# Will this change to a Trainium2 kernel pass its check?

The kernel runs 3 model parts in a row (vith, stable3, phimoe) on the 8 cores of one Trainium2 chip. It is written with Tile and Bass and kept as a source tree under src/, which a build step joins into one file. The check builds it, runs it in the instruction-level simulator with the race detector on, and compares the outputs with a reference. The source before the change passes.

## The change

~~~diff
--- a/src/vith/norm2.py
+++ b/src/vith/norm2.py
@@ -58,17 +58,19 @@
         (range(4, 8), k.dve, s.d_free, s.d_full, d, k.pd[d % 2]),
         (range(8, 10), k.dve, s.d_free, s.d_full, d + 1, k.pd[(d + 1) % 2]),
     ):
-        ps = blocks(slot, len(js), 256)
         pe.wait_ge(free, max(n - 1, 0))
-        for i in range(2):
-            op = flip(k, ps[:, :, i * 128 : i * 128 + 128], T.h2r[:, i], slice(0, 128), js, 10)
+        for x, j in enumerate(js):
+            for i in range(2):
+                lo = x % 2 * 256 + i * 128
+                op = pe.matmul(slot[:, x // 2, lo : lo + 128], T.h2r[:, i, j::10], T.eye[:], start=True, stop=True)
         op.then_inc(full, 1)
         eng.wait_ge(full, n + 1)
         for x, j in enumerate(js):
+            ps = slot[:, x // 2, x % 2 * 256 : x % 2 * 256 + 256]
             if eng is k.act:
-                op = eng.activation(out[:, j], ps[:, x], FN.Identity, scale=col(k, "g_m", j), bias=col(k, "b_m", j))
+                op = eng.activation(out[:, j], ps, FN.Identity, scale=col(k, "g_m", j), bias=col(k, "b_m", j))
             else:
-                op = eng.tensor_scalar(out[:, j], ps[:, x], col(k, "g_m", j), col(k, "b_m", j), OP.mult, OP.add)
+                op = eng.tensor_scalar(out[:, j], ps, col(k, "g_m", j), col(k, "b_m", j), OP.mult, OP.add)
         op.then_inc(free, 1)
     return a + 1, d + 2
 
--- a/src/vith/order.py
+++ b/src/vith/order.py
@@ -135,11 +135,15 @@
     a, d = norm2.columns(k, 6, a, d)
     norm2.send(k, a, d)
     norm2.add_bias(k, 6)
-    warm.keep_d(k, d, k.t.raw3[:, 0, 0].rearrange("p j c -> p (j c)")[:, :512], 12)
+    some = k.t.raw3[:, 0, 0].rearrange("p j c -> p (j c)")[:, :512]
+    warm.keep_d(k, d, some, 12)
     warm.table(k, FN.Gelu_apprx_tanh)
     for j in range(4, 6):
         weights.combine(k, j)
-    return norm2.first_columns(k, a, d)
+    a, d = norm2.first_columns(k, a, d)
+    for _ in range(3):
+        k.pe.matmul(k.pa[a % 2][:, 0, :], k.t.eye[:], some, start=True, stop=True)
+    return a, d
 def fold(k, g, d):
     d = finish.fold_group(k, g, d)
     finish.give_credit(k, g, d)
~~~

## Review

The first hunk of the diff lies in src/vith/norm2.py near line 58 and replaces flip over blocks with single matmuls. What does the surrounding function do, and which waits guard the slots?

~~~text
$ cat -n src/vith/norm2.py | sed -n '1,80p'
1	from src.common import norm
2	from src.common.consts import col
3	from src.common.exchange import GAIN, push
4	from src.common.flip import blocks, flip
5	from src.common.stream import N
6	from src.common.types import FN, OP
7	from src.vith.config import GROUPS
8	ROWS = slice(0, 96)
9	def part(k, n, cols, after_d):
10	    k.dve.wait_ge(k.s.d_free, after_d)
11	    return norm.part(k, n, k.t.x1[:], ROWS, 1280, range(cols.start // 320, cols.stop // 320))
12	def rows(k, n, last):
13	    norm.root(k, n, ROWS, last)
14	    norm.center(k, n, k.t.x1[:], ROWS, k.t.h2[:])
15	def add_bias(k, n):
16	    s, T, pool = k.s, k.t, k.pool
17	    pool.wait_ge(s.ld[N["b_down"] % 16], 16 * (N["b_down"] // 16 + 1))
18	    pool.wait_ge(s.n_xn, n + 1)
19	    pool.tensor_tensor(T.x1[:], T.x1[:], T.b_down[:], OP.add).then_inc(s.xo, 1)
20	def columns(k, n, a, d):
21	    s, T, pe = k.s, k.t, k.pe
22	    pe.wait_ge(s.n_xn, n + 1)
23	    halves = blocks(k.pa[a % 2], 4, 96), blocks(k.pd[d % 2], 6, 96)
24	    pe.wait_ge(s.a_free, max(a - 1, 0))
25	    flip(k, halves[0], T.h2[:], ROWS, range(4), 10).then_inc(s.a_full, 1)
26	    pe.wait_ge(s.d_free, max(d - 1, 0))
27	    flip(k, halves[1], T.h2[:], ROWS, range(4, 10), 10).then_inc(s.d_full, 1)
28	    k.act.wait_ge(s.colf, 2)
29	    k.act.wait_ge(s.a_full, a + 1)
30	    k.dve.wait_ge(s.d_full, d + 1)
31	    for j in range(10):
32	        ps = (halves[0][:, j] if j < 4 else halves[1][:, j - 4]).rearrange("p (u i q) -> p u i q", u=3, i=2)
33	        if j < 4:
34	            op = k.act.activation(T.h2T[:, :, j], ps, FN.Identity, scale=col(k, "g_m", j), bias=col(k, "b_m", j))
35	        else:
36	            op = k.dve.tensor_scalar(T.h2T[:, :, j], ps, col(k, "g_m", j), col(k, "b_m", j), OP.mult, OP.add)
37	        if j in (3, 9):
38	            op.then_inc((s.a_free, s.d_free)[j == 9], 1)
39	    return a + 1, d + 1
40	def send_first(k, n):
41	    u = GROUPS[0]
42	    k.pool.wait_ge(k.s.n_xn, n + 1)
43	    push(k, k.t.h2r[:], k.t.h2[32 * u : 32 * u + 32, :], k.s.r_h20, k.s.t_h2, repeat="R (i p) n -> S (R p) i n", sizes={"i": 2})
44	def send(k, after_a, after_d):
45	    s, T = k.s, k.t
46	    k.pool.wait_ge(s.a_free, after_a)
47	    k.pool.wait_ge(s.d_free, after_d)
48	    for u, recv in zip(GROUPS[1:], (s.r_h21, s.r_h22)):
49	        push(k, T.all2[:, u], T.h2T[:, u], recv, s.t_h2, repeat="R p j i q -> S p R j i q")
50	def first_group(k):
51	    return k.t.all2[:, GROUPS[0]].rearrange("p r j i q -> p (r j i q)").rearrange("p (j n) -> p j n", j=10)
52	def first_columns(k, a, d):
53	    s, T, pe = k.s, k.t, k.pe
54	    pe.wait_ge(s.r_h20, GAIN)
55	    out = first_group(k)
56	    for js, eng, free, full, n, slot in (
57	        (range(4), k.act, s.a_free, s.a_full, a, k.pa[a % 2]),
58	        (range(4, 8), k.dve, s.d_free, s.d_full, d, k.pd[d % 2]),
59	        (range(8, 10), k.dve, s.d_free, s.d_full, d + 1, k.pd[(d + 1) % 2]),
60	    ):
61	        ps = blocks(slot, len(js), 256)
62	        pe.wait_ge(free, max(n - 1, 0))
63	        for i in range(2):
64	            op = flip(k, ps[:, :, i * 128 : i * 128 + 128], T.h2r[:, i], slice(0, 128), js, 10)
65	        op.then_inc(full, 1)
66	        eng.wait_ge(full, n + 1)
67	        for x, j in enumerate(js):
68	            if eng is k.act:
69	                op = eng.activation(out[:, j], ps[:, x], FN.Identity, scale=col(k, "g_m", j), bias=col(k, "b_m", j))
70	            else:
71	                op = eng.tensor_scalar(out[:, j], ps[:, x], col(k, "g_m", j), col(k, "b_m", j), OP.mult, OP.add)
72	        op.then_inc(free, 1)
73	    return a + 1, d + 2
~~~

The second hunk lies in src/vith/order.py near line 135 and adds three matmuls into k.pa after first_columns. What runs before and after that function, and who uses k.pa next?

~~~text
$ cat -n src/vith/order.py | sed -n '90,169p'
90	    a = value_rows(1, a)
91	    d = scored = attend.row_max(k, 0, 2, d, cols)
92	    for i in range(2, 4):
93	        a = value_rows(i, a)
94	    for n in range(4):
95	        if n < 3:
96	            d = attend.row_max(k, n + 1, 0, d, cols)
97	        d = lifted = attend.lift_part(k, n, d, scored)
98	        if n < 3:
99	            d = attend.row_max(k, n + 1, 1, d, cols)
100	        else:
101	            warm.keep_d(k, d, k.t.qkT[:, 0, :512], 2)
102	        a = attend.weights(k, n, 0, a, lifted)
103	        if n:
104	            d = attend.values(k, n - 1, d, held)
105	            if n == 2:
106	                out_proj.send_mix(k, 0, d)
107	        else:
108	            a = value_rows(4, a)
109	        if n < 3:
110	            d = scored = attend.row_max(k, n + 1, 2, d, cols)
111	        for j in range(1, 3):
112	            a = attend.weights(k, n, j, a, lifted)
113	            if n == 0 and j == 1:
114	                a = value_rows(5, a)
115	        held = a
116	    warm.keep_d(k, d, k.t.qkT[:, 0, :512], 5)
117	    d = attend.values(k, 3, d, held)
118	    return a, d
119	def owner(k, a, d):
120	    out_proj.send_mix(k, 1, d)
121	    warm.keep_d(k, d, k.t.qkT[:, 0, :512], 8)
122	    weights.combine(k, 0)
123	    a, d = out_proj.flip_mix(k, a, d)
124	    warm.keep_d(k, d, k.t.qkT[:, 0, :512], 2)
125	    after = a, d
126	    for j in range(1, 4):
127	        weights.combine(k, j)
128	    for cols in (slice(0, 640), slice(640, 960), slice(960, 1280)):
129	        d = out_proj.project(k, cols, d, *after)
130	        last = norm2.part(k, 6, cols, d)
131	    phimoe_load.first(k, d)
132	    norm2.rows(k, 6, last)
133	    norm2.send_first(k, 6)
134	    a = weights.bias(k, a)
135	    a, d = norm2.columns(k, 6, a, d)
136	    norm2.send(k, a, d)
137	    norm2.add_bias(k, 6)
138	    warm.keep_d(k, d, k.t.raw3[:, 0, 0].rearrange("p j c -> p (j c)")[:, :512], 12)
139	    warm.table(k, FN.Gelu_apprx_tanh)
140	    for j in range(4, 6):
141	        weights.combine(k, j)
142	    return norm2.first_columns(k, a, d)
143	def fold(k, g, d):
144	    d = finish.fold_group(k, g, d)
145	    finish.give_credit(k, g, d)
146	    return d
147	def mlp_groups(k, a, d):
148	    for f in range(HID):
149	        a = mlp.up(k, 0, GROUPS[0], f, a, d)
150	    weights.combine(k, 6)
151	    phimoe_load.middle(k, a)
152	    held = a
153	    for i in range(2):
154	        a, d = mlp.down(k, 0, i, a, d, held)
155	        mlp.send(k, 0, i, a, d)
156	    for f in range(HID):
157	        a = mlp.up(k, 1, GROUPS[1], f, a, d)
158	        if f % 2 == 0:
159	            weights.combine(k, 7 + f // 2)
160	    held = a
161	    sends = []
162	    for i in range(2):
163	        a, d = mlp.down(k, 1, i, a, d, held, None if i else lambda d: fold(k, 0, d))
164	        if i == 0:
165	            finish.norm_group(k, 7, 0, d)
166	        sends.append((i, a, d))
167	    for f in range(HID):
168	        a = mlp.up(k, 2, GROUPS[2], f, a, d)
169	        if f == 0:
~~~

The norm2.py lines showed first_columns waiting for a_free at a-1 and d_free at n-1, and order.py line 142 returning its counts. Following flip and blocks imported at norm2.py line 4: how do they lay out the slot and issue the transposes?

~~~text
$ grep -rnE . src/common/flip.py
1:from src.common.types import BF
2:def blocks(slot, n, width):
3:    return slot[:, 0, : n * width // 2].bitcast(BF).rearrange("p (n w) -> p n w", n=n)
4:def flip(k, out, src, rows, js, n):
5:    for i, j in enumerate(js):
6:        op = k.pe.transpose(out[:, i, :], src[rows, j::n], k.t.eye[rows, rows])
7:    return op
~~~

The order.py lines showed mlp.up as the first later call that receives a, so the new matmuls use the slot it takes. Names from the diff: where are pa, pd, raw3, h2r and eye placed, written and read across src?

~~~text
$ grep -rnE '\b(raw3|h2r)\b|k\.pa\b|(pa|pd|eye|k\.pd) ?=|"(pa|pd|eye)"' src
src/stable3/plan.py:8:    "raw3": (101376, (128, 3, 2, 10, 320), BF, 0, 3),
src/stable3/finish.py:4:    s, T, pe, act, rows, slot = k.s, k.t, k.pe, k.act, slice(32 + 32 * g, 64 + 32 * g), k.pa[a % 2]
src/stable3/weights.py:14:    act.activation(tmp, T.raw3[:, :, 0, j, :], FN.Copy, scale=col(k, "g_s", j)).then_inc(s.cb_a, 1)
src/stable3/weights.py:16:    dve.scalar_tensor_tensor(T.w3[:, j], T.raw3[:, :, 1, j, :], col(k, "g_s", 10 + j), tmp, OP.mult, OP.add).then_inc(s.cb_d, 1)
src/stable3/weights.py:23:    s, T, pe, act, slot = k.s, k.t, k.pe, k.act, k.pa[a % 2]
src/stable3/weights.py:31:            op = pe.matmul(slot[rows, b, :480], T.bcol[:, n, :], T.raw3[:, :, n // 10, n % 10, b * 160 : b * 160 + 160], start=n < 4, stop=n >= 16)
src/stable3/out_proj.py:6:    out = blocks(k.pa[a % 2], 3, 128)
src/stable3/out_proj.py:17:    eng, free, full, ps = ((k.act, s.a_free, s.a_full, k.pa), (k.dve, s.d_free, s.d_full, k.pd))[c % 2]
src/stable3/attend.py:23:    T, ps, n = k.t, k.pa[a % 2], (i + 1) * 128
src/stable3/load.py:14:            load(k, f"{n}{h}", t.raw3[:, i, h], I[f"stable3_w_{n}"][h * 1280 : h * 1280 + 1280, :].rearrange("(p j) n -> p j n", p=128))
src/stable3/qkv.py:28:    slot, parts = k.pa[n % 2], {"qk": (0, 1), "v": (2,)}[part]
src/stable3/qkv.py:67:    out = blocks(k.pa[a % 2], 8, 128)
src/common/arena.py:26:    k.pa, k.pd = ([nc.alloc_psum_tensor(f"{r}{i}", [128, 2, 512], mybir.dt.float32) for i in range(2)] for r in ("pa", "pd"))
src/common/arena.py:28:    return (k.pa[0], k.pd[0], k.pa[1], k.pd[1])[a % 4], max(a - 3, 0)
src/common/sections.py:4:        "qkT P w_o w_up w_down own b_o b_down xo got mix mT h2 h2T x1 all2 h2r hid0 hid1 part0 part1 part2 inbox y0 n1 nT row3 "
src/common/sections.py:5:        "bcol rows4 angles raw3 w3 tmp3 alln hn w_o3 gates gates_f chosen chosen_b count route pick pick_g back gates_all "
src/common/sections.py:16:    return [getattr(k.t, n)[:] for n in TILES[name]] + [p[:] for p in k.pa + k.pd]
src/common/consts.py:4:    "eye": (0, (128, 128), BF, 0, 8),
src/vith/norm2.py:23:    halves = blocks(k.pa[a % 2], 4, 96), blocks(k.pd[d % 2], 6, 96)
src/vith/norm2.py:43:    push(k, k.t.h2r[:], k.t.h2[32 * u : 32 * u + 32, :], k.s.r_h20, k.s.t_h2, repeat="R (i p) n -> S (R p) i n", sizes={"i": 2})
src/vith/norm2.py:57:        (range(4), k.act, s.a_free, s.a_full, a, k.pa[a % 2]),
src/vith/norm2.py:64:            op = flip(k, ps[:, :, i * 128 : i * 128 + 128], T.h2r[:, i], slice(0, 128), js, 10)
src/vith/mlp.py:13:    ps = k.pa[a % 2][:, 0, :256]
src/vith/mlp.py:36:        eng, free, full, n, ring = ((k.act, s.a_free, s.a_full, a, k.pa), (k.dve, s.d_free, s.d_full, d, k.pd))[c]
src/vith/order.py:87:        return qkv.project(k, "v", t, a, 0, lambda k, a: (k.pa[a % 2], max(a - 1, cols)))
src/vith/order.py:138:    warm.keep_d(k, d, k.t.raw3[:, 0, 0].rearrange("p j c -> p (j c)")[:, :512], 12)
src/vith/plan.py:29:    "h2r": (183936, (128, 2, 1280), BF, 2, 3),
src/vith/out_proj.py:21:    halves = blocks(k.pa[a % 2], 5, 96), blocks(k.pd[d % 2], 5, 96)
src/vith/attend.py:19:    T, ps = k.t, k.pa[a % 2]
src/phimoe/experts.py:62:    return ((k.act, s.a_free, s.a_full, a, k.pa[a % 2]), (k.dve, s.d_free, s.d_full, d, k.pd[d % 2]))[q % 2]
src/phimoe/experts.py:78:    s, T, pe, act, slot = k.s, k.t, k.pe, k.act, k.pa[a % 2]
src/phimoe/further.py:7:    T, pa, pd = k.t, k.pa, k.pd
~~~

The diff hunk in order.py repeats the operand of warm.keep_d without its wait. Following warm from there: what do keep_d and table issue on which engines, and do they wait for a_free or only for d_free?

~~~text
$ grep -rnE . src/vith/warm.py
grep: src/vith/warm.py: No such file or directory
~~~

No src/vith/warm.py exists, so keep_d and table were not shown. The raw3 and pa list showed weights.combine on ACT and DVE over raw3. Following the same names: in which file is keep_d defined, and who calls keep_d or table?

~~~text
$ grep -rnE 'def (keep_d|keep|table)|import.*warm|warm\.(keep|table)|k\.pe\.wait|\bkeep\(' src
src/stable3/order.py:1:from src.common import warm
src/stable3/order.py:37:        warm.table(k, FN.Exp)
src/stable3/attend.py:12:    k.pe.wait_ge(k.s.a_free, after_a)
src/stable3/attend.py:24:    k.pe.wait_ge(k.s.d_free, after_d)
src/stable3/qkv.py:68:    k.pe.wait_ge(s.rp, 2 * t + 2)
src/stable3/qkv.py:69:    k.pe.wait_ge(s.a_free, max(a - 1, 0))
src/common/warm.py:2:    k.pe.wait_ge(k.s.cst, 2)
src/common/warm.py:3:    k.pe.wait_ge(k.s.cst_d, 1)
src/common/warm.py:6:def keep_d(k, d, data, count):
src/common/warm.py:7:    k.pe.wait_ge(k.s.d_free, max(d - 1, 0))
src/common/warm.py:10:def table(k, fn):
src/common/softmax.py:8:    k.pe.wait_ge(s.d_free, max(d - 1, 0))
src/common/softmax.py:15:    k.pe.wait_ge(s.d_free, after)
src/common/softmax.py:24:    k.pe.wait_ge(s.a_free, max(a - 1, 0))
src/vith/order.py:1:from src.common import arena, consts, exchange, warm
src/vith/order.py:13:    k.pe.wait_ge(k.s.a_free, free)
src/vith/order.py:26:    warm.table(k, FN.Exp)
src/vith/order.py:101:            warm.keep_d(k, d, k.t.qkT[:, 0, :512], 2)
src/vith/order.py:116:    warm.keep_d(k, d, k.t.qkT[:, 0, :512], 5)
src/vith/order.py:121:    warm.keep_d(k, d, k.t.qkT[:, 0, :512], 8)
src/vith/order.py:124:    warm.keep_d(k, d, k.t.qkT[:, 0, :512], 2)
src/vith/order.py:138:    warm.keep_d(k, d, k.t.raw3[:, 0, 0].rearrange("p j c -> p (j c)")[:, :512], 12)
src/vith/order.py:139:    warm.table(k, FN.Gelu_apprx_tanh)
src/vith/finish.py:10:    k.pe.wait_ge(s.cst_d, 2)
src/vith/finish.py:33:    k.pe.wait_ge(s.n_xn, n + 1)
src/vith/finish.py:34:    k.pe.wait_ge(s.d_free, max(d - 1, 0))
src/vith/attend.py:10:    k.pe.wait_ge(k.s.a_free, after_a)
src/vith/attend.py:21:    k.pe.wait_ge(k.s.d_free, after)
src/vith/qkv.py:23:    k.pe.wait_ge(s.a_free, max(free, after_a))
src/phimoe/experts.py:59:        k.pe.wait_ge(k.s.ld[n % 16], 16 * (n // 16 + 1))
src/phimoe/experts.py:65:    k.pe.wait_ge(s.r_h, GAIN)
src/phimoe/experts.py:68:        k.pe.wait_ge(free, max(n - 1, 0))
src/phimoe/experts.py:97:    k.pe.wait_ge(s.d_free, d)
src/phimoe/experts.py:104:    k.pe.wait_ge(k.s.d_free, d)
src/phimoe/experts.py:107:        k.pe.wait_ge(free, max(n - 1, 0))
src/phimoe/order.py:1:from src.common import warm
src/phimoe/order.py:9:    warm.keep_d(k, d, some(k), 3)
src/phimoe/order.py:20:    warm.keep_d(k, d, some(k), 23)
~~~

The raw3 list held lines of src/stable3/weights.py, and order.py calls weights.bias at line 134 and weights.combine at line 141. Does anything there make PE wait for ACT after norm2.columns, and when are the raw3 columns j read?

~~~text
$ cat -n src/stable3/weights.py | sed -n '1,45p'
1	from src.common.consts import COLS, col
2	from src.common.stream import N
3	from src.common.types import FN, OP
4	def combine(k, j):
5	    s, T, act, dve = k.s, k.t, k.act, k.dve
6	    if j == 0:
7	        act.wait_ge(s.colf, 3)
8	        for n in ("q0", "k0", "v0"):
9	            act.wait_ge(s.ld[N[n] % 16], 16 * (N[n] // 16 + 1))
10	        for n in ("q1", "k1", "v1"):
11	            dve.wait_ge(s.ld[N[n] % 16], 16 * (N[n] // 16 + 1))
12	    act.wait_ge(s.cb_d, max(j - 1, 0))
13	    tmp = T.tmp3[:, j % 2].rearrange("p (s c) -> p s c", s=3)
14	    act.activation(tmp, T.raw3[:, :, 0, j, :], FN.Copy, scale=col(k, "g_s", j)).then_inc(s.cb_a, 1)
15	    dve.wait_ge(s.cb_a, j + 1)
16	    dve.scalar_tensor_tensor(T.w3[:, j], T.raw3[:, :, 1, j, :], col(k, "g_s", 10 + j), tmp, OP.mult, OP.add).then_inc(s.cb_d, 1)
17	def bias_columns(k):
18	    n = N["b_s"]
19	    k.dve.wait_ge(k.s.ld[n % 16], 16 * (n // 16 + 1))
20	    lo = COLS["b_s"][0]
21	    k.dve.tensor_copy(k.t.bcol[:, :, 0], k.t.cols[:, lo : lo + 20])
22	def bias(k, a):
23	    s, T, pe, act, slot = k.s, k.t, k.pe, k.act, k.pa[a % 2]
24	    pe.wait_ge(s.colf, 3)
25	    for n in ("q0", "q1", "k0", "k1", "v0", "v1"):
26	        pe.wait_ge(s.ld[N[n] % 16], 16 * (N[n] // 16 + 1))
27	    pe.wait_ge(s.a_free, max(a - 1, 0))
28	    for b in range(2):
29	        for n in range(20):
30	            rows = slice(32 * (n % 4), 32 * (n % 4) + 32)
31	            op = pe.matmul(slot[rows, b, :480], T.bcol[:, n, :], T.raw3[:, :, n // 10, n % 10, b * 160 : b * 160 + 160], start=n < 4, stop=n >= 16)
32	    op.then_inc(s.a_full, 1)
33	    act.wait_ge(s.a_full, a + 1)
34	    act.copy(T.row3[:], slot[:, :, :480]).then_inc(s.a_free, 1)
35	    return a + 1
~~~

The list showed mlp.py line 13 taking k.pa at a % 2 for the first 256 columns, the slot of the new matmuls. Which wait precedes its first matmul, and does it start each bank anew?

~~~text
$ cat -n src/vith/mlp.py | sed -n '1,60p'
1	from src.common.consts import col
2	from src.common.exchange import GAIN, SENT, scatter_tile
3	from src.common.stream import N
4	from src.common.types import FN
5	from src.vith.config import HID, KT
6	from src.vith.norm2 import first_group
7	def hidden(k, g):
8	    return (k.t.hid0, k.t.hid1)[g % 2]
9	def part(k, m):
10	    return ((k.t.part0[:], k.s.t_p0), (k.t.part1[:], k.s.t_p1), (k.t.part2[:], k.s.t_p2))[m % 3]
11	def up(k, g, u, f, a, d):
12	    s, T, pe = k.s, k.t, k.pe
13	    ps = k.pa[a % 2][:, 0, :256]
14	    if f == 0:
15	        if g:
16	            pe.wait_ge((s.r_h21, s.r_h22)[g - 1], GAIN)
17	        pe.wait_ge(s.ld[N["w_up"] % 16], 16 * (N["w_up"] // 16 + 1))
18	    pe.wait_ge(s.a_free, max(a - 1, 0))
19	    for j in range(KT):
20	        if g == f == 0 and j in (0, 4, 8):
21	            pe.wait_ge((s.a_free, s.d_free)[j > 0], (a, d - 1, d)[j // 4])
22	        tokens = T.all2[:, u, :, j].rearrange("p r i q -> p i r q") if g else first_group(k)[:, j]
23	        op = pe.matmul(ps, T.w_up[:, j, f::HID], tokens, start=j == 0, stop=j == KT - 1)
24	    op.then_inc(s.a_full, 1)
25	    k.act.wait_ge(s.a_full, a + 1)
26	    k.act.activation(hidden(k, g)[:, f, :], ps, FN.Gelu_apprx_tanh, bias=col(k, "b_up", f)).then_inc(s.a_free, 1)
27	    return a + 1
28	def down(k, g, i, a, d, after_a, between=None):
29	    s, T, pe = k.s, k.t, k.pe
30	    m = 2 * g + i
31	    room, sent = part(k, m)
32	    pe.wait_ge(s.ld[N["w_down"] % 16], 16 * (N["w_down"] // 16 + 1))
33	    for c in range(2):
34	        if c and between:
35	            d = between(d)
36	        eng, free, full, n, ring = ((k.act, s.a_free, s.a_full, a, k.pa), (k.dve, s.d_free, s.d_full, d, k.pd))[c]
37	        ps = ring[n % 2]
38	        pe.wait_ge(free, max(n - 1, 0))
39	        for h in range(2):
40	            lo = c * 640 + h * 320
41	            for f in range(HID):
42	                if c == h == 0:
43	                    pe.wait_ge(s.a_free, after_a - HID + 1 + f)
44	                op = pe.matmul(ps[:, h, :320], hidden(k, g)[:, f, i * 128 : i * 128 + 128], T.w_down[:, f, lo : lo + 320], start=f == 0, stop=f == HID - 1)
45	        op.then_inc(full, 1)
46	        eng.wait_ge(full, n + 1)
47	        if m >= 3:
48	            eng.wait_ge(sent, SENT * (m // 3))
49	        out = room[:, c * 640 : c * 640 + 640].rearrange("p (h n) -> p h n", h=2)
50	        (eng.copy if eng is k.act else eng.tensor_copy)(out, ps[:, :, :320]).then_inc(free, 1)
51	    return a + 1, d + 1
52	def send(k, g, i, after_a, after_d):
53	    s = k.s
54	    room, sent = part(k, 2 * g + i)
55	    if g == 2 and i == 0:
56	        k.pool.wait_ge(s.cr0, GAIN)
57	    k.pool.wait_ge(s.a_free, after_a)
58	    k.pool.wait_ge(s.d_free, after_d)
59	    scatter_tile(k, k.t.inbox[:, 1 - g % 2, i], room, (s.r_in0, s.r_in1)[g % 2], sent)
~~~

The grep placed keep_d at src/common/warm.py line 6 with a d_free wait at d-1; weights.py combine puts no wait on PE, and mlp.py line 18 waits for a_free only after the new matmuls. Which slot does keep_d write, and what orders it?

~~~text
$ cat -n src/common/warm.py | sed -n '1,20p'
1	def start(k, count):
2	    k.pe.wait_ge(k.s.cst, 2)
3	    k.pe.wait_ge(k.s.cst_d, 1)
4	    for _ in range(count):
5	        k.pe.matmul(k.pd[1][:, 0, :128], k.t.eye[:], k.t.eye[:], start=True, stop=True)
6	def keep_d(k, d, data, count):
7	    k.pe.wait_ge(k.s.d_free, max(d - 1, 0))
8	    for _ in range(count):
9	        k.pe.matmul(k.pd[d % 2][:, 0, :], k.t.eye[:], data, start=True, stop=True)
10	def table(k, fn):
11	    k.act.wait_ge(k.s.cst_d, 1)
12	    k.act.activation(k.t.mv[:, 0, 7:8], k.t.eps[:, 0:1], fn)
~~~

The weights.py lines showed raw3 read by combine, with no PE wait. From phimoe_load.first and middle in order.py lines 131 and 151: what waits precede the loads?

~~~text
$ grep -rnE . src/phimoe/load.py
1:import concourse.bass as bass
2:from src.common.exchange import GAIN, SENT
3:from src.common.stream import load
4:from src.phimoe import experts
5:from src.phimoe.config import PIECES
6:from src.phimoe.plan import FIRST
7:from src.vith.load import column
8:def early(k):
9:    column(k, "g_p", k.ins["phimoe_g_m"])
10:    column(k, "b_p", k.ins["phimoe_b_m"])
11:    gates = k.ins["phimoe_gates"].rearrange("(i p) x -> p i x", p=128)
12:    load(k, "gates", k.t.gates[:], gates[:, :, bass.ds(k.pid * 2, 2)])
13:    load(k, "gates_all", k.t.gates_all[:], gates)
14:def piece(k, n, x, i, window):
15:    T, m = k.t, 16 // PIECES
16:    w = k.ins[f"phimoe_w_{n}"][x].rearrange("(p j) n -> p j n", p=128)[:, m * i : m * i + m]
17:    load(k, f"{n}{x}{i}", experts.block(k, n, x, slice(m * i, m * i + m)), w, window=window)
18:def first(k, after_d):
19:    k.sp.wait_ge(k.s.d_full, after_d)
20:    for n, name in enumerate(FIRST):
21:        if n == 1:
22:            k.sp.wait_ge(k.s.r_h22, GAIN)
23:        piece(k, "gate", int(name[4]), int(name[5]), 16 if n < 1 else 3)
24:def middle(k, after_a):
25:    k.sp.wait_ge(k.s.a_free, after_a)
26:    k.sp.wait_ge(k.s.cb_d, 10)
27:    k.sp.wait_ge(k.s.r_in0, 2 * GAIN)
28:    for i in range(PIECES - 2, PIECES):
29:        piece(k, "gate", 1, i, 3)
30:    for i in range(2):
31:        for x in range(2):
32:            piece(k, "up", x, i, 3)
33:def middle_b(k):
34:    k.sp.wait_ge(k.s.r_n1, GAIN)
35:    for i in range(2, PIECES):
36:        for x in range(2):
37:            piece(k, "up", x, i, 3)
38:def late_b(k, after_d):
39:    t, w = k.t, k.ins["phimoe_w_down"]
40:    for sem in (k.s.t_p1, k.s.t_p2, k.s.t_q1):
(54 lines in all)
~~~

The norm2.py line 54 wait is on r_h20, and lines 42 to 43 send its data before columns. Who raises a_free and r_h20 in src/vith and src/common, and could any of them put ACT's columns reads before PE?

~~~text
$ grep -rnE 'r_h20|GAIN =|then_inc\(s\.(a_free|d_free|n_xn)|\.a_free|all_engine_barrier|TileContext' src
src/stable3/finish.py:6:    pe.wait_ge(s.a_free, max(a - 1, 0))
src/stable3/finish.py:15:    op.then_inc(s.a_free, 1)
src/stable3/finish.py:18:    k.pool.wait_ge(k.s.a_free, after_a)
src/stable3/finish.py:21:    k.pool.wait_ge(k.s.a_free, after_a)
src/stable3/finish.py:25:    k.pool.wait_ge(k.s.a_free, after_a)
src/stable3/weights.py:27:    pe.wait_ge(s.a_free, max(a - 1, 0))
src/stable3/weights.py:34:    act.copy(T.row3[:], slot[:, :, :480]).then_inc(s.a_free, 1)
src/stable3/out_proj.py:8:    pe.wait_ge(s.a_free, max(a - 1, 0))
src/stable3/out_proj.py:13:    k.act.copy(T.mT3[:, i % 2], out).then_inc(s.a_free, 1)
src/stable3/out_proj.py:17:    eng, free, full, ps = ((k.act, s.a_free, s.a_full, k.pa), (k.dve, s.d_free, s.d_full, k.pd))[c % 2]
src/stable3/out_proj.py:20:        pe.wait_ge(s.a_free, after_a)
src/stable3/out_proj.py:43:    k.pool.wait_ge(s.a_free, after_a)
src/stable3/attend.py:12:    k.pe.wait_ge(k.s.a_free, after_a)
src/stable3/attend.py:35:    pe.wait_ge(s.a_free, after_a)
src/stable3/qkv.py:32:        pe.wait_ge(s.a_free, max(n - 1, 0))
src/stable3/qkv.py:46:        act.copy(T.v3[:, t, :, :80], heads[:, 0]).then_inc(s.a_free, 1)
src/stable3/qkv.py:51:        act.copy(rest[:, :, :, 20:80], heads[:, :, :, 20:]).then_inc(s.a_free, 1)
src/stable3/qkv.py:58:    dve.wait_ge(s.a_free, after_a)
src/stable3/qkv.py:69:    k.pe.wait_ge(s.a_free, max(a - 1, 0))
src/stable3/qkv.py:74:    k.act.copy(T.qkT3[:, :, t * 128 : t * 128 + 128], out).then_inc(s.a_free, 1)
src/common/sections.py:21:    return {use: tiles(k, name) for use in ((k.s.a_full, a), (k.s.a_free, a), (k.s.d_full, d), (k.s.d_free, d))}
src/common/fold.py:18:    op.then_inc(s.d_free, 1)
src/common/exchange.py:2:GAIN = 16
src/common/exchange.py:3:PAIR_GAIN = 32
src/common/sems.py:14:    "r_mix", "r_h20", "r_h21", "r_h22",
src/common/softmax.py:11:    k.dve.tensor_reduce(out, scores, axis, OP.max, negate=True).then_inc(s.d_free, 1)
src/common/softmax.py:20:    k.dve.tensor_copy(out, moved).then_inc(s.d_free, 1)
src/common/softmax.py:24:    k.pe.wait_ge(s.a_free, max(a - 1, 0))
src/common/softmax.py:29:    op.then_inc(s.a_free, 1)
src/common/softmax.py:37:    dve.tensor_tensor(out, sums[:, :, :80], r.unsqueeze(2).to_broadcast([128, count, 80]), OP.mult).then_inc(s.d_free, 1)
src/vith/norm2.py:24:    pe.wait_ge(s.a_free, max(a - 1, 0))
src/vith/norm2.py:38:            op.then_inc((s.a_free, s.d_free)[j == 9], 1)
src/vith/norm2.py:43:    push(k, k.t.h2r[:], k.t.h2[32 * u : 32 * u + 32, :], k.s.r_h20, k.s.t_h2, repeat="R (i p) n -> S (R p) i n", sizes={"i": 2})
src/vith/norm2.py:46:    k.pool.wait_ge(s.a_free, after_a)
src/vith/norm2.py:54:    pe.wait_ge(s.r_h20, GAIN)
src/vith/norm2.py:57:        (range(4), k.act, s.a_free, s.a_full, a, k.pa[a % 2]),
src/vith/mlp.py:18:    pe.wait_ge(s.a_free, max(a - 1, 0))
src/vith/mlp.py:21:            pe.wait_ge((s.a_free, s.d_free)[j > 0], (a, d - 1, d)[j // 4])
src/vith/mlp.py:26:    k.act.activation(hidden(k, g)[:, f, :], ps, FN.Gelu_apprx_tanh, bias=col(k, "b_up", f)).then_inc(s.a_free, 1)
src/vith/mlp.py:36:        eng, free, full, n, ring = ((k.act, s.a_free, s.a_full, a, k.pa), (k.dve, s.d_free, s.d_full, d, k.pd))[c]
(72 lines in all)
~~~

The lines placed keep_d in pd and its wait on d_free, and r_h20 came from the push before columns; middle waits for a_free, while the byte ranges of experts.block were not shown. How does the library's race detector order accesses, by clocks or by time?

~~~text
$ grep -rnE '([Rr]ace.?[Dd]etect|vector.?clock|happens.?before|[Dd]ata race)' docs
(library or docs, not printed)
~~~

The docs grep did not show whether the detector uses clocks or time, but line 206 of the PSUM page says unordered accesses of two engines to one bank and quadrant are reported. The decisive pair is the ACT reads of norm2.columns against the new PE writes. Does the check report that pair?

## Verdict

1. The change writes the first_columns transposes as plain matmuls against eye, and adds three PE matmuls into bank 0 of pa after its return.
2. Transposes: pa and pd are float32 [128, 2, 512] (arena.py:26). For x = 0..3 the 256-wide block starts at 0 or 256 of bank x // 2, so all fit. The reader uses the same slices after full reaches n + 1. Values likely stay the same.
3. Added matmuls: let first_columns enter with a. It returns a + 1 (norm2.py:73), so they write pa[(a + 1) % 2]. norm2.columns used that same slot with count a - 1 (line 23). ACT reads its bank 0 (line 34) and then raises a_free to a (line 38).
4. Safety therefore needs a_free >= a on PE. PE has only a_free >= a - 1 (line 62); the wait for a comes later, at mlp.py:18.
5. Other covers: r_h20 is sent before columns (order.py:133); the d_free waits at d - 1 and d count DVE reads; keep_d waits for d_free at d - 1; combine adds no PE wait; Pool's wait for a_free (norm2.py:46) serves the later sends. None orders ACT before PE.
6. raw3: middle waits for a_free after the ups. The addresses of first's loads were not read, so that hazard stays open, weighed as small.
7. The missing a_free wait weighs most: PE overwrites a bank that ACT may still read, a data race.

Forecast: data race.

## The check

~~~text
tile_stack_vith_stable3_phimoe.py: 45 modules, 1779 lines
E   concourse.bass_interp.WorkerRaceCondition: Worker process crashed during simulation: 1 (exit code 1), 2 (exit code 1), 3 (exit code 1), 4 (exit code 1), 5 (exit code 1), 6 (exit code 1), 7 (exit code 1), 8 (exit code 1)
E   Worker 1 raised bass_rust.PsumBankConflict: PSUM bank conflict (core 0): PE WRITE(pa0) and the earlier Activation READ(pa0) both use PSUM bank 0, partitions 0-31, and nothing orders them: the earlier instruction is Activation instruction #59 and engine PE is only synchronized with Activation instructions through #55. Two engines may not access one 2048-byte PSUM bank within the same 32-partition quadrant at the same time, reads included and whether or not their bytes overlap (here partitions 0-127 on Activation and 0-127 on PE): the bank is one single-ported RAM per partition and the hardware does not arbitrate. On trn2 the NEFF runs to completion and NRT reports TRAINIUM_NC_ERROR_TYPE_PSUM_COLLISION (NRT_EXEC_COMPLETED_WITH_ERR, code 1004), a colliding read can return corrupted data and a colliding Activation or DVE write is mostly dropped; measured for every pairing of a PE write, an Activation read or write and a DVE read or write in one block, clean across quadrants and across banks. Order the two with a semaphore wait, or put them on different banks. (neuron-cc's scheduler f
E   Prior Instruction I-1442 : ACT Activation out=[dt.bfloat16@timed_kernel/h2T_132_set+96:[[960, 128], [320, 3], [1, 32]]] in=[dt.bfloat16@pa0_set+288:[[2048, 128], [1, 96]], dt.float32@timed_kernel/colf_101_set+33:[[117, 128], [1, 1]], dt.float32@timed_kernel/colf_101_set+23:[[117, 128], [1, 1]], 0] func=ActivationFunctionType.Identity  update:S[a_free]++1 layer=timed_kernel
E   Current Instruction I-1516 :  PE Matmult out=[dt.float32@pa0_set:[[1024, 128], [1, 512]]] in=[dt.bfloat16@timed_kernel/raw3_150_set:[[19200, 128], [1, 512]], dt.bfloat16@timed_kernel/eye_94_set:[[128, 128], [1, 128]]] start_tensor_calc=True stop_tensor_calc=True tile_size=(128, 128) tile_position=(0, 0)  layer=timed_kernel
E   Prior READ AP: PhysicalAccessPattern(ap=[[2048, 128], [1, 96]], offset=288, dtype=dt.bfloat16, dynamic_ap_info=None, memref='pa0', memsetref='pa0_set', shape_register=None, bass_ap=None)
E   Current WRITE AP: PhysicalAccessPattern(ap=[[1024, 128], [1, 512]], offset=0, dtype=dt.float32, dynamic_ap_info=None, memref='pa0', memsetref='pa0_set', shape_register=None, bass_ap=None)
E   Prior Instruction Traceback:
E     File "test_sim_stack_vith_stable3_phimoe.py", line 1161, in test_tile_stack_vith_stable3_phimoe
E       _rtest()
E     File "test_sim_stack_vith_stable3_phimoe.py", line 867, in test_tile_stack_vith_stable3_phimoe
E       _ret = tile_stack_vith_stable3_phimoe_kernel(tc, ins, outs)
E     File "src/main.py:13, in tile_stack_vith_stable3_phimoe_kernel
E       schedule__run(common_kernel__open_kernel(tc, ins, outs))
E     File "src/schedule.py:27, in schedule__run
E       a, d = vith_order__owner(k, a, d)
E     File "src/vith/order.py:135, in vith_order__owner
E       a, d = vith_norm2__columns(k, 6, a, d)
E     File "src/vith/norm2.py:34, in vith_norm2__columns
E       op = k.act.activation(T.h2T[:, :, j], ps, common_types__FN.Identity, scale=common_consts__col(k, "g_m", j), bias=common_consts__col(k, "b_m", j))
E   Current Instruction Traceback:
E     File "test_sim_stack_vith_stable3_phimoe.py", line 1161, in test_tile_stack_vith_stable3_phimoe
E       _rtest()
E     File "test_sim_stack_vith_stable3_phimoe.py", line 867, in test_tile_stack_vith_stable3_phimoe
E       _ret = tile_stack_vith_stable3_phimoe_kernel(tc, ins, outs)
E     File "src/main.py:13, in tile_stack_vith_stable3_phimoe_kernel
E       schedule__run(common_kernel__open_kernel(tc, ins, outs))
E     File "src/schedule.py:27, in schedule__run
E       a, d = vith_order__owner(k, a, d)
E     File "src/vith/order.py:145, in vith_order__owner
E       k.pe.matmul(k.pa[a % 2][:, 0, :], k.t.eye[:], some, start=True, stop=True)
E   (The other workers' errors are in this exception's `raised`, and on stderr.)
1 failed
~~~

## Finding the cause

The check reported PsumBankConflict on pa0: the earlier ACT read comes from norm2.py line 34, the PE write from order.py line 145, which answers the question with yes. Does a wait of PE for a_free at a - 1, placed ahead of the three matmuls, let the kernel pass?

The message names a PE write to pa0 from src/vith/order.py line 145, unordered with an ACT read of pa0 from src/vith/norm2.py line 34. norm2.columns, with count a - 1, filled this slot, and its last ACT read (j = 3) raises a_free to a. first_columns, with count a, takes the other slot and waits on PE for a_free >= a - 1, then returns a + 1. The three added matmuls write pa[(a + 1) % 2], again the slot of columns, with no wait of their own. PE is synchronized with ACT through instruction 55, while the read is instruction 59. The wait for a_free >= a comes later, in mlp.up (src/vith/mlp.py line 18). The added loop in order.py set it off.

~~~diff
--- a/src/vith/order.py
+++ b/src/vith/order.py
@@ -141,6 +141,7 @@
     for j in range(4, 6):
         weights.combine(k, j)
     a, d = norm2.first_columns(k, a, d)
+    k.pe.wait_ge(k.s.a_free, max(a - 1, 0))
     for _ in range(3):
         k.pe.matmul(k.pa[a % 2][:, 0, :], k.t.eye[:], some, start=True, stop=True)
     return a, d
~~~

The kernel likely passes: PE waits until ACT has finished the columns reads of pa0, a count that needs no later PE work, so no deadlock is expected. The residual risk is a race on raw3 with the loads of phimoe_load.first, whose addresses were not read.

~~~text
tile_stack_vith_stable3_phimoe.py: 45 modules, 1780 lines
Relative error of output 0 in the simulator: 3.503e-03
Relative error of output 1 in the simulator: 5.013e-03
Relative error of output 2 in the simulator: 6.033e-03
1 passed
~~~

## Why

The three matmuls added after norm2.first_columns in src/vith/order.py write pa[a % 2] with the returned count, the slot that norm2.columns filled and ACT reads at src/vith/norm2.py line 34. With a as the count on entry to first_columns, those reads are finished once a_free reaches a, but PE had waited only for a - 1. The check reported PsumBankConflict on pa0 between that read and the PE write. With one added PE wait for a_free, at the returned count minus one, the kernel passed, the rewritten transposes still in place.

To carry away: in these runs a PE write into a pa slot failed where no PE wait covered ACT's earlier reads of it, and held where PE first waited for a_free at the writer's own count minus one.

Read before the verdict: src/vith/norm2.py:1-80, src/vith/order.py:90-169, src/stable3/weights.py:1-45, src/vith/mlp.py:1-60, src/common/warm.py:1-20.
